# Will this change to a Trainium2 kernel pass its check?

The kernel runs 3 model parts in a row (falcon3, mt5d, qwen306) on the 8 cores of one Trainium2 chip. It is written with Tile and Bass and kept as a source tree under src/, which a build step joins into one file. The check builds it, runs it in the instruction-level simulator with the race detector on, and compares the outputs with a reference. The source before the change passes.

## The change

~~~diff
--- a/src/common/arena.py
+++ b/src/common/arena.py
@@ -6,8 +6,9 @@
 BANK = 2048
 ALIGN = 32
 class Buf:
-    def __init__(self, name, shape, dtype, first, last, rows=P):
+    def __init__(self, name, shape, dtype, first, last, rows=P, inside=None):
         self.name, self.shape, self.dtype, self.first, self.last, self.rows = name, shape, dtype, first, last, rows
+        self.inside = inside
     @property
     def nbytes(self):
         n = mybir.dt.size(self.dtype)
@@ -50,7 +51,8 @@
     def __init__(self, tc, stack, bufs):
         self.bufs = {b.name: b for b in bufs}
         assert len(self.bufs) == len(bufs), "two buffers share a name"
-        self.offsets = pack(bufs)
+        self.offsets = pack([b for b in bufs if not b.inside])
+        self.offsets.update({b.name: self.offsets[b.inside[0]] + b.inside[1] for b in bufs if b.inside})
         self.pool = stack.enter_context(tc.sbuf_pool(name="arena", bufs=1))
         self.psum = stack.enter_context(tc.psum_pool(name="banks", bufs=1))
         self.made, self.count = {}, 0
--- a/src/falcon3/down.py
+++ b/src/falcon3/down.py
@@ -1,4 +1,5 @@
 from src.common import dense
+from src.common.fill import gate
 from src.common.types import ALU, BF, F32, P, X
 from src.falcon3.config import CHUNKS, FIRST, MLP_LANES, NEXT_CHUNKS, source, width
 def chain_part(k):
@@ -19,6 +20,8 @@
     hids = dense.chunks(a[f"f.hid{lane}"])
     per = 512 // n
     for group in range(CHUNKS // per):
+        if (group + 1) * per > NEXT_CHUNKS:
+            yield from gate(k, "C1")
         ps = k.ps(1, [P, per, n], F32)
         for i in range(per):
             dense.turned(k, ps[:, i, :], a["f.w_dn"], hids, (per * group + i) * P)
--- a/src/falcon3/plan.py
+++ b/src/falcon3/plan.py
@@ -11,7 +11,7 @@
     "falcon3_w_up": (None, EVERY),
     "falcon3_w_down": (EVERY, None),
 }
-GU_LAST = ("C2", "C2", "C2", "C2")
+GU_LAST = ("C2", "C2", "C3", "C3")
 def bufs():
     out = [
         Buf("f.x", (2, WIDTH), BF, "in", "qkv"),
@@ -50,8 +50,8 @@
         n = width(i)
         out += [
             Buf(f"f.hid{i}", (HID_CHUNKS, n), BF, "C0" if i else "gu0", "C3" if i else "C2"),
-            Buf(f"f.part{i}", (CHUNKS, n), BF, "C2" if i else "C0", "C4" if i else "C3"),
-            Buf(f"f.parts{i}", (8, 2, n), BF, "C2" if i else "gu2", "C5" if i else "C3"),
+            Buf(f"f.part{i}", (CHUNKS, n), BF, "C2" if i else "C0", "C4" if i else "C2"),
+            Buf(f"f.parts{i}", (8, 2, n), BF, "C2" if i else "gu2", "C5" if i else "C2"),
             Buf(f"f.x2b{i}", (2, n), BF, "C1", "C5"),
             Buf(f"f.x2s{i}", (8, 2, n), BF, "C3" if i else "C1", "end"),
             Buf(f"f.y{i}", (WIDTH,), BF, "C5", "end", rows=n),
--- a/src/mt5d/plan.py
+++ b/src/mt5d/plan.py
@@ -8,13 +8,13 @@
 LATE = "C2"
 GATES = ("C2", "C3", "C4")
 def bufs():
-    out = [Buf(f"m.{w}", (CHUNKS, 128), BF, "C1" if w == "w_cq" else "gu0", "C1" if w in ("w_ck", "w_cv") else "end") for w in HEADS]
+    out = [Buf(f"m.{w}", (CHUNKS, 128), BF, "gu0" if w in HEADS[:3] else "C1", "C1" if w in ("w_ck", "w_cv") else "end") for w in HEADS]
     out += [
-        Buf("m.mem", (SOURCE // 128, 768), BF, "gu0", "C1"),
-        Buf("m.memT", (CHUNKS, SOURCE), BF, "C0", "C1"),
+        Buf("m.mem", (SOURCE // 128, 768), BF, "C1", "C1"),
+        Buf("m.memT", (CHUNKS, SOURCE), BF, "C1", "C1"),
         Buf("m.ckT", (SOURCE,), BF, "C0", "end"),
         Buf("m.cv", (SOURCE // 128, 128), BF, "C0", "end"),
-        Buf("m.w_o", (CHUNKS, 768), BF, "gu0", "end"),
+        Buf("m.w_o", (CHUNKS, 768), BF, "C1", "end"),
         Buf("m.w_co", (CHUNKS, 768), BF, LATE, "end"),
         Buf("m.w_gu", (2, CHUNKS, 256), BF, LATE, "end"),
         Buf("m.w_dn", (HID_CHUNKS, 768), BF, LATE, "end"),
@@ -55,11 +55,12 @@
 def memory(dst, k):
     return [(dst[:], k.ins["mt5d_mem"][:, :].rearrange("(t p) d -> p t d", p=128))]
 def loads():
-    head = {w: Load("C1" if w == "w_cq" else "gu0", f"m.{w}", head_columns(w)) for w in HEADS}
+    head = {w: Load("gu0" if w in HEADS[:3] else "C1", f"m.{w}", head_columns(w)) for w in HEADS}
     return [
-        *(head[w] for w in ("w_k", "w_q", "w_v", "w_ck", "w_cv")),
-        Load("gu0", "m.mem", memory),
-        Load("gu0", "m.w_o", rows("mt5d_w_o")),
+        *(head[w] for w in ("w_k", "w_q", "w_v")),
+        Load("C1", "m.mem", memory),
+        *(head[w] for w in ("w_ck", "w_cv")),
+        Load("C1", "m.w_o", rows("mt5d_w_o")),
         head["w_cq"],
         Load(LATE, "m.w_co", rows("mt5d_w_co")),
         Load(LATE, "m.w_gu", gate_up),
--- a/src/qwen306/attend.py
+++ b/src/qwen306/attend.py
@@ -7,7 +7,7 @@
     s = k.ps_wide(0, [P, keys], F32)
     for lo, hi in ((0, CACHE), (CACHE, keys)):
         for b in range(SEQS):
-            rhs = a["q.kT_past"][:, b, :] if lo == 0 else a["q.qkT"][:, 2, b : b + 1]
+            rhs = a[f"q.kT{b // 2}"][:, b % 2, :] if lo == 0 else a["q.qkT"][:, 2, b : b + 1]
             nc.tensor.matmul(s[:ROWS, lo:hi], lhsT=a["q.qz"][:, b, :], rhs=rhs, start=b == 0, stop=b == SEQS - 1)
     p = attention.softmax(k, s[:ROWS, :], ROWS, keys)
     yield 4.0, 2.0
--- a/src/qwen306/keys.py
+++ b/src/qwen306/keys.py
@@ -3,13 +3,13 @@
 from src.qwen306.config import BLOCKS, SCALE, SEQS
 def turn_cache(k):
     nc, a = k.nc, k.arena
-    for b in range(0, SEQS, 2):
+    for b in range(SEQS // 2):
         ps = k.ps(1, [P, 2, BLOCKS, P], BF)
         for i in range(2):
             for j in range(BLOCKS):
-                nc.tensor.transpose(ps[:, i, j, :], a["q.k_past"][:, b + i, j, :], k.c.ident[:])
-        out = a["q.kT_past"][:, b : b + 2, :].rearrange("p b (j c) -> p b j c", j=BLOCKS)
-        if b % 4:
+                nc.tensor.transpose(ps[:, i, j, :], a[f"q.k{b}"][:, i, j, :], k.c.ident[:])
+        out = a[f"q.kT{b}"][:].rearrange("p b (j c) -> p b j c", j=BLOCKS)
+        if b % 2:
             nc.vector.tensor_copy(out, ps[:])
         else:
             nc.scalar.copy(out, ps[:])
--- a/src/qwen306/plan.py
+++ b/src/qwen306/plan.py
@@ -13,11 +13,14 @@
     "qwen306_w_up": (None, EVERY),
     "qwen306_w_down": (EVERY, None),
 }
+PAIRS = SEQS // 2
+PAIR_BYTES = 2 * CACHE * 2
 def bufs():
     return [
-        Buf("q.k_past", (SEQS, BLOCKS, 128), BF, "C3", "C4"),
+        Buf("q.cache", (PAIRS + 1, 2 * CACHE), BF, "C3", "C5"),
+        *(Buf(f"q.k{i}", (2, BLOCKS, 128), BF, "C3", "C4", inside=("q.cache", PAIR_BYTES * (i + 1))) for i in range(PAIRS)),
+        *(Buf(f"q.kT{i}", (2, CACHE), BF, "C3", "C5", inside=("q.cache", PAIR_BYTES * i)) for i in range(PAIRS)),
         Buf("q.v_past", (SEQS, BLOCKS, 128), BF, "C4", "C5"),
-        Buf("q.kT_past", (SEQS, CACHE), BF, "C3", "C5"),
         Buf("q.w_q", (CHUNKS, 256), BF, "C3", "C4"),
         Buf("q.w_k", (CHUNKS, 128), BF, "C3", "C4"),
         Buf("q.w_v", (CHUNKS, 128), BF, "C3", "C4"),
@@ -50,11 +53,16 @@
         src = k.ins["qwen306_" + name][:, :, :, :].rearrange("b k (p j) e -> p (b k) j e", p=128)
         return [(dst[:, b : b + 8], src[:, b : b + 8]) for b in range(0, SEQS, 8)]
     return pairs
+def key_pair(i):
+    def pairs(dst, k):
+        src = k.ins["qwen306_k_past"][:, :, :, :].rearrange("b k (p j) e -> p (b k) j e", p=128)
+        return [(dst[:], src[:, 2 * i : 2 * i + 2])]
+    return pairs
 def gate_up(dst, k):
     return [(dst[:, i], k.ins[f"qwen306_w_{x}"][:, :].rearrange("(c p) n -> p c n", p=128)) for i, x in enumerate(("gate", "up"))]
 def loads():
     return [
-        Load("C3", "q.k_past", cache("k_past")),
+        *(Load("C3", f"q.k{i}", key_pair(i)) for i in range(PAIRS)),
         Load("C3", "q.w_k", rows("qwen306_w_k")),
         Load("C3", "q.w_q", rows("qwen306_w_q")),
         Load("C3", "q.w_v", rows("qwen306_w_v")),
--- a/src/schedule.py
+++ b/src/schedule.py
@@ -19,7 +19,7 @@
 from src.qwen306 import mlp as q_mlp
 from src.qwen306 import qkv as q_qkv
 LATENCY = 4.0
-SLOW = 10.0
+SLOW = 6.0
 def start(k):
     k.stream.enter("in")
     f_inputs.fetch(k)
@@ -54,13 +54,13 @@
         for n, _ in enumerate(f_mlp.part(k, 0, i, scales)):
             if i == 0 and n == 1:
                 scales[0] = f_wo.scales(k, 0)
-        if i == 2:
+        if i == 1:
             f_wo.project(k, 1)
 def lane_a(k):
     yield from f_down.parts(k, 0)
-    yield "dnA"
     yield 0, SLOW
     yield from f_down.total(k, 0)
+    yield "x2A"
     yield 0, SLOW
 def lane_b(k, scales):
     f_wo.normalise(k, 1)
@@ -107,8 +107,8 @@
     f_down.chain_part(k)
     k.c.make_pairs(k)
     q_keys.tables(k)
-    fill.add(then(m_memory.run(k), ["mem"]), "mem")
-    fill.add(then(lane_a(k), mt5_lane(k, 1)), "dnA", "self1")
+    fill.add(then(lane_a(k), mt5_lane(k, 1)), "x2A", "self1")
+    fill.add(then(late(k, "C1", m_memory.run(k)), ["mem"]), "mem")
     fill.add(then(lane_b(k, scales), mt5_lane(k, 2)), *(f"gu{i}" for i in range(PARTS)), "dnB")
     fill.add(then(late(k, "C3", q_keys.turn_cache(k)), ["keys"]), "keys")
     for lane in range(2):
@@ -125,12 +125,12 @@
     fill.chain(m_project.run(k, 0, a["m.w_o"], a["m.mixes0"], a["m.x0"], a["m.x1T0"], a["m.x1b0"]))
     fill.chain(m_cross.run(k, 0))
     fill.run(LATENCY)
-    fill.until("dnA", "gu0", "gu1", "gu2", "gu3")
+    fill.until("x2A", "gu0", "gu1")
     k.stream.enter("C3")
     fill.chain(m_project.run(k, 0, a["m.w_co"], a["m.cmixes0"], a["m.x1T0"], a["m.x2T0"], a["m.x2b0"]))
     fill.chain(m_mlp.run(k, 0))
     fill.run(LATENCY)
-    fill.until("dnB")
+    fill.until("gu2", "gu3", "dnB")
     k.stream.enter("C4")
     m_output.chain_total(k)
     fill.chain(q_qkv.run(k))
~~~

## Review

The change moves stage ranges of buffers, nests q.k and q.kT pairs inside q.cache, and reorders the gates in src/schedule.py. This read asks how src/schedule.py orders stages and lanes before the change.

~~~text
$ cat -n src/schedule.py | sed -n '1,80p'
1	from src.common import gains
2	from src.common.fill import Fill, gate
3	from src.falcon3 import attend as f_attend
4	from src.falcon3 import down as f_down
5	from src.falcon3 import inputs as f_inputs
6	from src.falcon3 import mlp as f_mlp
7	from src.falcon3 import qkv as f_qkv
8	from src.falcon3 import wo as f_wo
9	from src.falcon3.config import PARTS
10	from src.mt5d import cross as m_cross
11	from src.mt5d import memory as m_memory
12	from src.mt5d import mlp as m_mlp
13	from src.mt5d import output as m_output
14	from src.mt5d import project as m_project
15	from src.mt5d import selfattn as m_self
16	from src.mt5d.plan import GATES
17	from src.qwen306 import attend as q_attend
18	from src.qwen306 import keys as q_keys
19	from src.qwen306 import mlp as q_mlp
20	from src.qwen306 import qkv as q_qkv
21	LATENCY = 4.0
22	SLOW = 10.0
23	def start(k):
24	    k.stream.enter("in")
25	    f_inputs.fetch(k)
26	    k.c.load_tables(k)
27	    k.stream.enter("qkv")
28	    f_inputs.fetch_own(k)
29	    gains.load(k, "late", k.nc.gpsimd)
30	    gains.build(k, "early")
31	    f_inputs.normalise(k, 0)
32	    f_inputs.tables(k)
33	def falcon_attention(k):
34	    for name in "kq":
35	        f_qkv.turned(k, 0, name)
36	    p0 = f_attend.probabilities(k, 0)
37	    f_qkv.values(k, 0)
38	    f_inputs.normalise(k, 1)
39	    f_attend.mix(k, 0, p0)
40	    k.stream.enter("att")
41	    for name in "kq":
42	        f_qkv.turned(k, 1, name)
43	    f_qkv.values(k, 1)
44	    f_inputs.own_columns(k)
45	    gains.build(k, "late")
46	    f_wo.project(k, 0)
47	    k.stream.enter("wo")
48	    p1 = f_attend.probabilities(k, 1)
49	    f_attend.mix(k, 1, p1)
50	def falcon_mlp(k, scales):
51	    f_wo.normalise(k, 0)
52	    for i in range(PARTS):
53	        k.stream.enter(f"gu{i}")
54	        for n, _ in enumerate(f_mlp.part(k, 0, i, scales)):
55	            if i == 0 and n == 1:
56	                scales[0] = f_wo.scales(k, 0)
57	        if i == 2:
58	            f_wo.project(k, 1)
59	def lane_a(k):
60	    yield from f_down.parts(k, 0)
61	    yield "dnA"
62	    yield 0, SLOW
63	    yield from f_down.total(k, 0)
64	    yield 0, SLOW
65	def lane_b(k, scales):
66	    f_wo.normalise(k, 1)
67	    yield 0, 2.0
68	    scales[1] = f_wo.scales(k, 1)
69	    for i in range(PARTS):
70	        yield from f_mlp.part(k, 1, i, scales)
71	        yield f"gu{i}"
72	    yield 0, 2.0
73	    yield from f_down.parts(k, 1)
74	    yield "dnB"
75	    yield 0, SLOW
76	    yield from f_down.total(k, 1)
77	    yield 0, SLOW
78	def then(*gens):
79	    for g in gens:
80	        yield from g
~~~

This read asks how the second half of src/schedule.py enters stages C0 to C5 and what it waits for at each.

~~~text
$ cat -n src/schedule.py | sed -n '81,160p'
81	def mt5_lane(k, lane):
82	    a = k.arena
83	    yield from gate(k, GATES[0])
84	    m_memory.clear(k, lane)
85	    yield from m_self.run(k, lane)
86	    yield 0, SLOW
87	    yield f"self{lane}"
88	    yield from gate(k, GATES[1])
89	    yield from m_project.run(k, lane, a["m.w_o"], a[f"m.mixes{lane}"], m_self.source(k, lane), a[f"m.x1T{lane}"], a[f"m.x1b{lane}"])
90	    yield from m_cross.run(k, lane)
91	    yield 0, SLOW
92	    yield from gate(k, GATES[2])
93	    yield from m_project.run(k, lane, a["m.w_co"], a[f"m.cmixes{lane}"], a[f"m.x1T{lane}"], a[f"m.x2T{lane}"], a[f"m.x2b{lane}"])
94	    yield from m_mlp.run(k, lane)
95	    yield 0, SLOW
96	    yield from m_output.total(k, lane)
97	    yield from m_output.write(k, lane)
98	def late(k, step, gen):
99	    yield from gate(k, step)
100	    yield from gen
101	def run(k):
102	    a, fill, scales = k.arena, Fill(k), {}
103	    start(k)
104	    falcon_attention(k)
105	    falcon_mlp(k, scales)
106	    k.stream.enter("C0")
107	    f_down.chain_part(k)
108	    k.c.make_pairs(k)
109	    q_keys.tables(k)
110	    fill.add(then(m_memory.run(k), ["mem"]), "mem")
111	    fill.add(then(lane_a(k), mt5_lane(k, 1)), "dnA", "self1")
112	    fill.add(then(lane_b(k, scales), mt5_lane(k, 2)), *(f"gu{i}" for i in range(PARTS)), "dnB")
113	    fill.add(then(late(k, "C3", q_keys.turn_cache(k)), ["keys"]), "keys")
114	    for lane in range(2):
115	        fill.add(late(k, "C6", f_down.output(k, lane)))
116	    fill.add(late(k, "C5", m_output.write(k, 0)))
117	    fill.run(LATENCY)
118	    k.stream.enter("C1")
119	    m_memory.clear(k, 0)
120	    f_down.chain_total(k, a["m.x0"][:])
121	    fill.chain(m_self.run(k, 0))
122	    fill.run(LATENCY)
123	    fill.until("mem")
124	    k.stream.enter("C2")
125	    fill.chain(m_project.run(k, 0, a["m.w_o"], a["m.mixes0"], a["m.x0"], a["m.x1T0"], a["m.x1b0"]))
126	    fill.chain(m_cross.run(k, 0))
127	    fill.run(LATENCY)
128	    fill.until("dnA", "gu0", "gu1", "gu2", "gu3")
129	    k.stream.enter("C3")
130	    fill.chain(m_project.run(k, 0, a["m.w_co"], a["m.cmixes0"], a["m.x1T0"], a["m.x2T0"], a["m.x2b0"]))
131	    fill.chain(m_mlp.run(k, 0))
132	    fill.run(LATENCY)
133	    fill.until("dnB")
134	    k.stream.enter("C4")
135	    m_output.chain_total(k)
136	    fill.chain(q_qkv.run(k))
137	    fill.until("keys")
138	    k.stream.enter("C5")
139	    fill.chain(q_attend.run(k))
140	    fill.run(LATENCY)
141	    k.stream.enter("C6")
142	    fill.chain(q_mlp.hidden(k))
143	    fill.run(LATENCY)
144	    k.stream.enter("C7")
145	    q_mlp.output(k)
146	    fill.finish()
~~~

The change adds nested buffers to Buf and Arena. This read asks how src/common/arena.py packs buffers and hands out tiles from an offset.

~~~text
$ cat -n src/common/arena.py | sed -n '1,80p'
1	from random import Random
2	from concourse import mybir
3	from src.common.steps import WHEN
4	from src.common.types import P
5	LIMIT = 187 * 1024
6	BANK = 2048
7	ALIGN = 32
8	class Buf:
9	    def __init__(self, name, shape, dtype, first, last, rows=P):
10	        self.name, self.shape, self.dtype, self.first, self.last, self.rows = name, shape, dtype, first, last, rows
11	    @property
12	    def nbytes(self):
13	        n = mybir.dt.size(self.dtype)
14	        for d in self.shape:
15	            n *= d
16	        return -(-n // ALIGN) * ALIGN
17	def place(order):
18	    placed, top = [], 0
19	    for b in order:
20	        lo, hi = WHEN[b.first], WHEN[b.last]
21	        assert lo <= hi, b.name
22	        rivals = sorted((at, at + o.nbytes) for at, o in placed if WHEN[o.first] <= hi and lo <= WHEN[o.last])
23	        at = 0
24	        for start, end in rivals:
25	            if at + b.nbytes <= start:
26	                break
27	            at = max(at, end)
28	        placed.append((at, b))
29	        top = max(top, at + b.nbytes)
30	    return {b.name: at for at, b in placed}, top
31	def pack(bufs):
32	    rng, best = Random(7), (None, 1 << 30)
33	    for i in range(2000):
34	        spread = 0.02 * (i % 50)
35	        order = sorted(bufs, key=lambda b: -b.nbytes * (WHEN[b.last] - WHEN[b.first] + 1) ** (0.5 * (i % 3)) * rng.uniform(1 - spread, 1))
36	        offsets, top = place(order)
37	        if top < best[1]:
38	            best = offsets, top
39	        if top <= LIMIT:
40	            break
41	    assert best[1] <= LIMIT, f"the plan needs {best[1]} bytes a partition"
42	    return best[0]
43	class Ring:
44	    def __init__(self, *banks):
45	        self.banks, self.n = banks, 0
46	    def next(self):
47	        self.n += 1
48	        return self.banks[(self.n - 1) % len(self.banks)]
49	class Arena:
50	    def __init__(self, tc, stack, bufs):
51	        self.bufs = {b.name: b for b in bufs}
52	        assert len(self.bufs) == len(bufs), "two buffers share a name"
53	        self.offsets = pack(bufs)
54	        self.pool = stack.enter_context(tc.sbuf_pool(name="arena", bufs=1))
55	        self.psum = stack.enter_context(tc.psum_pool(name="banks", bufs=1))
56	        self.made, self.count = {}, 0
57	    def __getitem__(self, name):
58	        if name not in self.made:
59	            b = self.bufs[name]
60	            self.made[name] = self.pool.tile([b.rows, *b.shape], b.dtype, name=name.replace(".", "_"), tag=name, offset=self.offsets[name])
61	        return self.made[name]
62	    def bank(self, ring, shape, dtype, banks=1):
63	        i = ring.next() if isinstance(ring, Ring) else ring
64	        self.count += 1
65	        return self.psum.tile(list(shape), dtype, name=f"ps{self.count}", tag=f"bank{i}x{banks}", offset=i * BANK)
~~~

Arena.__getitem__ makes a tile on first use at its offset, and bytes come from WHEN ranges of Buf. Open hazards: nested q pairs, C1 starts of m.mem, m.w_o and m.memT, earlier f_wo.project for lane 1, the gate in down.py, GU_LAST at C3, the C2 ends of f.part0 and f.parts0. This read asks which falcon3 buffers start at which stage.

~~~text
$ cat -n src/falcon3/plan.py | sed -n '1,80p'
1	from src.common.arena import Buf
2	from src.common.stream import Load, rows
3	from src.common.types import BF, EVERY, F32
4	from src.falcon3.config import CHUNKS, FIRST, HID_CHUNKS, LANES, MLP_LANES, NEXT, NEXT_CHUNKS, PARTS, WIDTH, width
5	SHARDS = {
6	    "falcon3_w_q": (None, EVERY),
7	    "falcon3_w_k": (None, EVERY[:2]),
8	    "falcon3_w_v": (None, EVERY[:2]),
9	    "falcon3_w_o": (None, EVERY),
10	    "falcon3_w_gate": (None, EVERY),
11	    "falcon3_w_up": (None, EVERY),
12	    "falcon3_w_down": (EVERY, None),
13	}
14	GU_LAST = ("C2", "C2", "C2", "C2")
15	def bufs():
16	    out = [
17	        Buf("f.x", (2, WIDTH), BF, "in", "qkv"),
18	        Buf("f.junk", (WIDTH,), BF, "in", "qkv"),
19	        Buf("f.hT", (CHUNKS, 256), BF, "in", "qkv"),
20	        Buf("f.own", (2, 256), BF, "in", "att"),
21	        Buf("f.ownT", (2, 256), F32, "in", "gu2"),
22	        Buf("f.trig", (2, 2, 128), BF, "in", "in"),
23	        Buf("f.cos", (2, 256), F32, "in", "qkv"),
24	        Buf("f.sin", (2, 2, 256), F32, "in", "qkv"),
25	        Buf("f.w_k", (CHUNKS, 256), BF, "in", "qkv"),
26	        Buf("f.w_q", (CHUNKS, 256), BF, "in", "qkv"),
27	        Buf("f.w_v", (CHUNKS, 256), BF, "in", "qkv"),
28	        Buf("f.w_o", (CHUNKS, 256), BF, "in", "gu2"),
29	        Buf("f.w_dn", (HID_CHUNKS, WIDTH), BF, "wo", "C3"),
30	        Buf("f.kT", (2, 256), BF, "qkv", "att"),
31	        Buf("f.qT", (2, 256), BF, "qkv", "att"),
32	        Buf("f.v", (2, 256), BF, "qkv", "att"),
33	        Buf("f.partC", (NEXT_CHUNKS, FIRST), BF, "C0", "C1"),
34	        Buf("f.partsC", (8, NEXT_CHUNKS, FIRST), BF, "in", "C1"),
35	    ]
36	    for i in range(PARTS):
37	        out.append(Buf(f"f.gu{i}", (2, CHUNKS, 256), BF, ("in", "att", "wo", "wo")[i], GU_LAST[i]))
38	    for i, (lo, hi) in enumerate(LANES):
39	        n = hi - lo
40	        out += [
41	            Buf(f"f.mix{i}", (2, n), BF, "att", "wo"),
42	            Buf(f"f.mixes{i}", (CHUNKS, n), BF, "in", "gu2" if i else "wo"),
43	            Buf(f"f.x1T{i}", (2, n), F32, "wo", "C5"),
44	            Buf(f"f.x1b{i}", (2, n), BF, "wo", "C3" if i else "gu1"),
45	            Buf(f"f.x1s{i}", (CHUNKS, n), BF, "in", "C1"),
46	            Buf(f"f.sq{i}", (CHUNKS, n), BF, "C0" if i else "wo", "C1" if i else "gu2"),
47	            Buf(f"f.h{i}", (CHUNKS, n), BF, "C0" if i else "wo", GU_LAST[-1] if i else "gu3"),
48	        ]
49	    for i in range(len(MLP_LANES)):
50	        n = width(i)
51	        out += [
52	            Buf(f"f.hid{i}", (HID_CHUNKS, n), BF, "C0" if i else "gu0", "C3" if i else "C2"),
53	            Buf(f"f.part{i}", (CHUNKS, n), BF, "C2" if i else "C0", "C4" if i else "C3"),
54	            Buf(f"f.parts{i}", (8, 2, n), BF, "C2" if i else "gu2", "C5" if i else "C3"),
55	            Buf(f"f.x2b{i}", (2, n), BF, "C1", "C5"),
56	            Buf(f"f.x2s{i}", (8, 2, n), BF, "C3" if i else "C1", "end"),
57	            Buf(f"f.y{i}", (WIDTH,), BF, "C5", "end", rows=n),
58	        ]
59	    return out
60	def gate_up(part):
61	    def pairs(dst, k):
62	        cols = slice(part * 256, part * 256 + 256)
63	        views = [k.ins[f"falcon3_w_{x}"][:, :].rearrange("(c p) n -> p c n", p=128)[:, :, cols] for x in ("gate", "up")]
64	        return [(dst[:, i], v) for i, v in enumerate(views)]
65	    return pairs
66	def loads():
67	    out = [
68	        Load("qkv", "f.w_k", rows("falcon3_w_k")),
69	        Load("qkv", "f.w_q", rows("falcon3_w_q")),
70	        Load("qkv", "f.w_v", rows("falcon3_w_v")),
71	        Load("qkv", "f.w_o", rows("falcon3_w_o")),
72	    ]
73	    out += [Load(step, f"f.gu{i}", gate_up(i)) for i, step in enumerate(("qkv", "att", "wo", "wo"))]
74	    out.append(Load("wo", "f.w_dn", rows("falcon3_w_down", cols=(0, NEXT))))
75	    return out + [Load("C1", "f.w_dn", rows("falcon3_w_down", cols=(NEXT, WIDTH)))]
~~~

This call asks what src/common/fill.py holds for gate, Fill.add, Fill.until, Fill.chain and Fill.run.

~~~text
$ grep -rnE . src/common/fill.py
1:from src.common.steps import WHEN
2:class Fill:
3:    def __init__(self, k):
4:        self.k, self.now, self.threads, self.done, self.held = k, 0.0, [], set(), None
5:    def add(self, gen, *names):
6:        self.threads.append([gen, self.now, set(names)])
7:    def piece(self, thread):
8:        got = next(thread[0], None)
9:        self.held = thread if isinstance(got, tuple) and not got[1] else None
10:        if got is None:
11:            self.threads.remove(thread)
12:        elif isinstance(got, str):
13:            self.done.add(got)
14:        else:
15:            self.now += got[0]
16:            thread[1] = self.now + got[1]
17:    def run(self, us):
18:        end = self.now + us
19:        while self.now < end and self.threads:
20:            ready = [self.held] if self.held else [t for t in self.threads if t[1] <= self.now]
21:            if ready:
22:                self.piece(ready[0])
23:            else:
24:                self.now = min(end, min(t[1] for t in self.threads))
25:        self.now = max(self.now, end)
26:    def until(self, *names):
27:        for name in names:
28:            while name not in self.done:
29:                thread = self.held or next(t for t in self.threads if name in t[2])
30:                self.now = max(self.now, thread[1])
31:                self.piece(thread)
32:    def finish(self):
33:        while self.threads:
34:            self.run(1.0)
35:    def chain(self, gen):
36:        for cost, wait in gen:
37:            self.now += cost
38:            self.run(wait)
39:def gate(k, step):
40:    while WHEN[k.stream.step] < WHEN[step]:
(41 lines in all)
~~~

The diff adds a gate on C1 in src/falcon3/down.py before groups past NEXT_CHUNKS. This read asks what parts, total and output of that file read and write.

~~~text
$ cat -n src/falcon3/down.py | sed -n '1,80p'
1	from src.common import dense
2	from src.common.types import ALU, BF, F32, P, X
3	from src.falcon3.config import CHUNKS, FIRST, MLP_LANES, NEXT_CHUNKS, source, width
4	def chain_part(k):
5	    a = k.arena
6	    ps = k.ps(0, [P, NEXT_CHUNKS, FIRST], F32)
7	    hids = [x[:, 0:FIRST] for x in dense.chunks(a["f.hid0"])]
8	    for m in range(NEXT_CHUNKS):
9	        dense.turned(k, ps[:, m, :], a["f.w_dn"], hids, m * P)
10	    k.stream.hold(k.nc.vector.tensor_copy(a["f.partC"][:], ps[:]))
11	    k.ex.gather("f.partsC", "f.partC")
12	def chain_total(k, out):
13	    nc, a = k.nc, k.arena
14	    total = k.temp([P, NEXT_CHUNKS, FIRST], F32, "total")
15	    nc.vector.tensor_reduce(out=total[:], in_=a["f.partsC"][:].rearrange("p r c n -> p c n r"), axis=X, op=ALU.add)
16	    nc.vector.tensor_add(out, total[:], a["f.x1s0"][:, 0:NEXT_CHUNKS, 0:FIRST])
17	def parts(k, lane):
18	    nc, a, n = k.nc, k.arena, width(lane)
19	    hids = dense.chunks(a[f"f.hid{lane}"])
20	    per = 512 // n
21	    for group in range(CHUNKS // per):
22	        ps = k.ps(1, [P, per, n], F32)
23	        for i in range(per):
24	            dense.turned(k, ps[:, i, :], a["f.w_dn"], hids, (per * group + i) * P)
25	            yield n * 0.0048, 0
26	        out = a[f"f.part{lane}"][:, per * group : per * group + per, :]
27	        if group % 2:
28	            nc.vector.tensor_copy(out, ps[:])
29	        else:
30	            nc.scalar.copy(out, ps[:])
31	        yield 0, 0.1
32	    k.ex.scatter(f"f.parts{lane}", f"f.part{lane}")
33	def total(k, lane):
34	    nc, a, n = k.nc, k.arena, width(lane)
35	    src, tokens = source(lane)
36	    ps = k.ps(1, [P, 2, n], F32)
37	    for r in range(8):
38	        nc.tensor.matmul(ps[:], lhsT=k.c.ident[:], rhs=a[f"f.parts{lane}"][:, r], start=r == 0, stop=r == 7)
39	    nc.vector.tensor_add(a[f"f.x2b{lane}"][:], ps[:], a[f"f.x1T{src}"][:, :, tokens])
40	    k.ex.gather(f"f.x2s{lane}", f"f.x2b{lane}")
41	    yield n * 0.0087, 0.1
42	def output(k, lane):
43	    nc, a, n = k.nc, k.arena, width(lane)
44	    lo, hi = MLP_LANES[lane]
45	    x2 = a[f"f.x2s{lane}"][:].rearrange("p r c n -> p (r c) n")
46	    for half in range(2):
47	        ps = k.ps(1, [P, 8, P], BF)
48	        for c in range(8):
49	            nc.tensor.transpose(ps[:n, c, :], x2[:, 8 * half + c, :], k.c.ident[:])
50	        out = a[f"f.y{lane}"][:, 1024 * half : 1024 * half + 1024].rearrange("t (c e) -> t c e", c=8)
51	        if half:
52	            nc.vector.tensor_copy(out, ps[:n])
53	        else:
54	            nc.scalar.copy(out, ps[:n])
55	        yield 0.55, 0.1
56	    nc.sync.dma_start(out=k.outs[0][lo:hi, :], in_=a[f"f.y{lane}"][:])
~~~

Fill.until runs the named thread, and Fill.held keeps a thread whose tuple has a zero wait; line 41 was not in the listing. This read asks what pair gate yields, since a zero wait would hold a gated thread for ever.

~~~text
$ cat -n src/common/fill.py | sed -n '36,41p'
36	        for cost, wait in gen:
37	            self.now += cost
38	            self.run(wait)
39	def gate(k, step):
40	    while WHEN[k.stream.step] < WHEN[step]:
41	        yield 0, 0.5
~~~

gate yields a wait of 0.5, so a thread waiting at its gate is not held by Fill.piece. f_down.parts scatters f.parts and total gathers f.x2s. This read asks how src/common/exchange.py orders remote writes against the tiles of other cores and which semaphores it counts.

~~~text
$ cat -n src/common/exchange.py | sed -n '1,80p'
1	from src.common.types import CORES
2	ARRIVALS = 16
3	SENDS = 23
4	class Exchange:
5	    def __init__(self, k):
6	        self.k = k
7	        self.slots = iter(k.tc.take_collective_slots(SENDS))
8	    def send(self, to, out, mine, alone=False, **pattern):
9	        nc, arrived = self.k.nc, next(self.slots)
10	        nc.gpsimd.remote_dma_broadcast_einops(out, mine, remote_sem=arrived.sem, **pattern)
11	        nc.gpsimd.remote_wait_inc(arrived, ARRIVALS, acquire=[self.k.arena[to][:]], data_deps_only=not alone)
12	    def gather(self, to, what, mine=None, alone=False):
13	        mine = self.k.arena[what][:] if mine is None else mine
14	        self.send(to, flat(self.k.arena[to]), merge(mine), alone, repeat="R p f -> S p R f")
15	    def scatter(self, to, what):
16	        self.send(to, flat(self.k.arena[to]), flat(self.k.arena[what]), rearrange="R p S f -> S p R f")
17	def merge(ap):
18	    return ap if len(ap.shape) == 2 else ap.rearrange("p a b -> p (a b)")
19	def flat(tile):
20	    if len(tile.shape) == 4:
21	        return tile[:].rearrange("p r a b -> p r (a b)")
22	    if len(tile.shape) == 3 and tile.shape[1] != CORES:
23	        return tile[:].rearrange("p (r a) b -> p r (a b)", r=CORES)
24	    return tile[:]
~~~

Exchange.send is a broadcast and a remote_wait_inc on gpsimd with acquire; the receiver's tenancy is open. Nested buffers give two arena tiles the same bytes with separate tags. This call asks which documents describe overlapping tiles at a manual offset, their release and the waits on it.

~~~text
$ grep -rnE 'offset=|overlap|manual offset|fixed offset|remote_wait_inc' docs
(library or docs, not printed)
~~~

This call asks which lines of src send with gather, scatter or send.

~~~text
$ grep -rnE 'ex\.(gather|scatter|send)|\.hold\(|SEQS =|CACHE|BLOCKS =|PARTS =|NEXT|FIRST =|MLP_LANES|^LANES|tag_prefix' src
src/qwen306/config.py:1:SEQS = 16
src/qwen306/config.py:5:CACHE = 512
src/qwen306/config.py:6:BLOCKS = CACHE // 128
src/qwen306/mlp.py:27:    k.ex.gather("q.parts2", "q.part2")
src/qwen306/plan.py:4:from src.qwen306.config import BLOCKS, CACHE, CHUNKS, GROUP, HID, HID_CHUNKS, ROWS, SEQS
src/qwen306/plan.py:20:        Buf("q.kT_past", (SEQS, CACHE), BF, "C3", "C5"),
src/qwen306/attend.py:3:from src.qwen306.config import BLOCKS, CACHE, CHUNKS, GROUP, ROWS, SEQS
src/qwen306/attend.py:6:    keys = CACHE + 1
src/qwen306/attend.py:8:    for lo, hi in ((0, CACHE), (CACHE, keys)):
src/qwen306/attend.py:15:    nc.vector.tensor_scalar_mul(new[:ROWS, :], k.c.ident[:ROWS, :ROWS], p[:ROWS, CACHE : CACHE + 1])
src/qwen306/attend.py:30:    k.ex.gather("q.parts1", "q.part1")
src/mt5d/selfattn.py:3:from src.falcon3.config import MLP_LANES
src/mt5d/selfattn.py:10:    i, first = next((i, a) for i, (a, b) in enumerate(MLP_LANES) if a <= lo and hi <= b)
src/mt5d/selfattn.py:40:    k.ex.gather(f"m.mixes{lane}", f"m.mix{lane}")
src/mt5d/cross.py:14:    k.ex.gather(f"m.cmixes{lane}", f"m.cmix{lane}")
src/mt5d/config.py:1:LANES = ((0, 16), (16, 128), (128, 192))
src/mt5d/config.py:6:BLOCKS = tuple((i * 128, i * 128 + 128) for i in range(SOURCE // 128))
src/mt5d/mlp.py:22:        k.stream.hold(ready)
src/mt5d/mlp.py:23:    k.ex.gather(f"m.parts{lane}", f"m.part{lane}")
src/mt5d/heads.py:33:            k.stream.hold(ready)
src/falcon3/down.py:3:from src.falcon3.config import CHUNKS, FIRST, MLP_LANES, NEXT_CHUNKS, source, width
src/falcon3/down.py:6:    ps = k.ps(0, [P, NEXT_CHUNKS, FIRST], F32)
src/falcon3/down.py:8:    for m in range(NEXT_CHUNKS):
src/falcon3/down.py:10:    k.stream.hold(k.nc.vector.tensor_copy(a["f.partC"][:], ps[:]))
src/falcon3/down.py:11:    k.ex.gather("f.partsC", "f.partC")
src/falcon3/down.py:14:    total = k.temp([P, NEXT_CHUNKS, FIRST], F32, "total")
src/falcon3/down.py:16:    nc.vector.tensor_add(out, total[:], a["f.x1s0"][:, 0:NEXT_CHUNKS, 0:FIRST])
src/falcon3/down.py:32:    k.ex.scatter(f"f.parts{lane}", f"f.part{lane}")
src/falcon3/down.py:40:    k.ex.gather(f"f.x2s{lane}", f"f.x2b{lane}")
src/falcon3/down.py:44:    lo, hi = MLP_LANES[lane]
src/falcon3/config.py:1:LANES = ((0, 128), (128, 256))
src/falcon3/config.py:2:MLP_LANES = ((0, 128), (128, 256))
src/falcon3/config.py:10:PARTS = 4
src/falcon3/config.py:11:NEXT = 768
src/falcon3/config.py:12:NEXT_CHUNKS = NEXT // 128
src/falcon3/config.py:13:FIRST = 16
src/falcon3/config.py:16:    lo, hi = MLP_LANES[lane]
src/falcon3/config.py:19:    return MLP_LANES[lane][1] - MLP_LANES[lane][0]
src/falcon3/plan.py:4:from src.falcon3.config import CHUNKS, FIRST, HID_CHUNKS, LANES, MLP_LANES, NEXT, NEXT_CHUNKS, PARTS, WIDTH, width
src/falcon3/plan.py:33:        Buf("f.partC", (NEXT_CHUNKS, FIRST), BF, "C0", "C1"),
(48 lines in all)
~~~

The shown constants give groups of 512 // 128 = 4 chunks, with NEXT_CHUNKS 768 // 128 = 6, so the gate stands before the second group. The order of memory reuse by Tile is open. The docs search pointed to docs/trainium-docs/programming-models/02-tile.md line 48 on tiles with offsets. This read asks which waits Tile adds.

~~~text
$ cat -n docs/trainium-docs/programming-models/02-tile.md | sed -n '46,74p'
(library or docs, not printed)
~~~

The offset page says a first write waits for the last use of earlier tiles on its bytes. The nested pairs q.kT1 over q.k0 need the real order of reads. This read asks how src/qwen306/keys.py yields.

~~~text
$ cat -n src/qwen306/keys.py | sed -n '1,40p'
1	from src.common import gains
2	from src.common.types import ALU, BF, P
3	from src.qwen306.config import BLOCKS, SCALE, SEQS
4	def turn_cache(k):
5	    nc, a = k.nc, k.arena
6	    for b in range(0, SEQS, 2):
7	        ps = k.ps(1, [P, 2, BLOCKS, P], BF)
8	        for i in range(2):
9	            for j in range(BLOCKS):
10	                nc.tensor.transpose(ps[:, i, j, :], a["q.k_past"][:, b + i, j, :], k.c.ident[:])
11	        out = a["q.kT_past"][:, b : b + 2, :].rearrange("p b (j c) -> p b j c", j=BLOCKS)
12	        if b % 4:
13	            nc.vector.tensor_copy(out, ps[:])
14	        else:
15	            nc.scalar.copy(out, ps[:])
16	        yield 0.55, 0.1
17	def tables(k):
18	    nc, a = k.nc, k.arena
19	    same = a["q.same"]
20	    nc.gpsimd.memset(same[:], 0.0)
21	    for g in range(2):
22	        part = same[:, :, g * SEQS : g * SEQS + SEQS]
23	        nc.gpsimd.affine_select(out=part, in_=part, compare_op=ALU.not_equal, fill=1.0, base=0, pattern=[[1, SEQS], [-1, SEQS]], channel_multiplier=0)
24	    perm = a["q.perm"]
25	    for half in range(2):
26	        nc.vector.tensor_copy(perm[:, half * 64 : half * 64 + 64], k.c.ident[:, 64 - half * 64 : 128 - half * 64])
27	    cos, sin = (gains.columns(k, f"twice qwen306_{x}") for x in ("cos", "sin"))
28	    for i, (name, scale) in enumerate((("qn", SCALE), ("qn", SCALE), ("kn", 1.0))):
29	        own, other = gains.columns(k, f"qwen306_g_{name}"), gains.columns(k, f"swap qwen306_g_{name}")
30	        t = a["q.turn"]
31	        nc.vector.tensor_scalar(out=t[:, i, 0:1], in0=own, scalar1=cos, scalar2=scale, op0=ALU.mult, op1=ALU.mult)
32	        nc.vector.tensor_scalar(out=t[0:64, i, 1:2], in0=other[0:64], scalar1=sin[0:64], scalar2=-scale, op0=ALU.mult, op1=ALU.mult)
33	        nc.vector.tensor_scalar(out=t[64:128, i, 1:2], in0=other[64:128], scalar1=sin[64:128], scalar2=scale, op0=ALU.mult, op1=ALU.mult)
~~~

gpsimd blocking at a remote wait and the result of pack were not shown and are weighed as open. Does the changed kernel pass the check?

## Verdict

1. The change nests the key pairs, starts mt5d loads later, keeps f.gu2, f.gu3 and f.h1 to C3, and ends f.part0 and f.parts0 at C2.
2. Nested pairs: a pair has 2*512*2 = 2048 bytes. q.kT(i) shares bytes with q.k(i-1), transposed one piece earlier. 02-tile.md says that the first write waits for the earlier tile's last use. The copy reads PSUM, so no instruction reads and writes these bytes. Closed.
3. f.w_dn columns from 768 load at C1. Group 1 needs 8 > 6 chunks, so the gate stops it, before k.ps; it yields 0.5, so no thread is held. Closed.
4. Lifetimes: until "x2A" in C2 covers total(0), the reader of f.parts0; until gu2, gu3 and dnB in C3 covers f.gu2, f.gu3, f.h1.
5. Remote writes: f.parts1 may lie on m.mem or m.memT, ended at C1. until("mem") puts their reads before total(0), whose f.x2s0 gather precedes the f.parts1 scatter. That a Pool wait blocks later sends was not read: open, likely sound.
6. Packing: C3 gains f.gu2, f.gu3 and f.h1 but loses f.part0, f.parts0 and most of one key copy; C2 is unchanged. The pack result was not seen: open, likely fits. Weighed most, items 5 and 6 come out as a pass.

Forecast: passes.

## The check

~~~text
tile_stack_falcon3_mt5d_qwen306.py: 39 modules, 1373 lines
Relative error of output 0 in the simulator: 4.922e-03
Relative error of output 1 in the simulator: 7.880e-03
Relative error of output 2 in the simulator: 7.826e-03
1 passed
~~~

## What the pass rests on

The check passed, with relative errors of 4.922e-03, 7.880e-03 and 7.826e-03, so the changed kernel passes; that does not show why. The C1 gate in src/falcon3/down.py is chosen, since lane A now stands first in Fill. Is that gate what keeps the reads of f.w_dn behind its C1 load?

The gate on C1 in parts of src/falcon3/down.py holds lane A until the C1 load of f.w_dn columns from 768 is emitted. The memory thread, itself gated, no longer fills C0. Without the gate, group 0 costs 4 * 128 * 0.0048 = 2.4576, group 1 starts at 2.5576, and chunk 6 (columns 768 to 895) is emitted at 2.5576 + 2 * 0.6144 = 3.7864, before 4.0 ends C0. PE should then read f.w_dn bytes that no load has written: a bad read.

~~~diff
--- a/src/falcon3/down.py
+++ b/src/falcon3/down.py
@@ -20,8 +20,6 @@
     hids = dense.chunks(a[f"f.hid{lane}"])
     per = 512 // n
     for group in range(CHUNKS // per):
-        if (group + 1) * per > NEXT_CHUNKS:
-            yield from gate(k, "C1")
         ps = k.ps(1, [P, per, n], F32)
         for i in range(per):
             dense.turned(k, ps[:, i, :], a["f.w_dn"], hids, (per * group + i) * P)
~~~

Bad read: the simulator should stop at a PE matmul of parts in src/falcon3/down.py that reads uninitialized bytes of f_w_dn, in columns from 768, likely on all 8 workers, with no race report and no deadlock.

~~~text
tile_stack_falcon3_mt5d_qwen306.py: 39 modules, 1371 lines
E   concourse.bass_interp.WorkerFailure: Worker process crashed during simulation: 1 (exit code 1), 2 (exit code 1), 3 (exit code 1), 4 (exit code 1), 5 (exit code 1), 6 (exit code 1), 7 (exit code 1), 8 (exit code 1)
E   Worker 1 raised RuntimeError: Attempt to read data for sbuf tensor f_w_dn_518 (id: 60) accessed memory that's potentially conflicting with
E     - f_w_v_138 (debug: Some(OpDebugInfo(OpDebugInfoData { op_name: None, tensorizer_id: None, filename: Some("tile_stack_falcon3_mt5d_qwen306.py"), lineno: Some(79), bass_funcname: Some("common_arena__Arena.__getitem__"), kernel_name: Some("test_tile_stack_falcon3_mt5d_qwen306:timed_kernel"), 
E    [len(self.mem_ids) = 331]
E   caused by RuntimeError: in instruction I-4416: OpDebugInfo(OpDebugInfoData { op_name: None, tensorizer_id: None, filename: Some("tile_stack_falcon3_mt5d_qwen306.py"), lineno: Some(464), bass_funcname: Some("common_dense__turned"), kernel_name: Some("test_tile_stack_falcon3_mt5d_qwen306:timed_kernel"), 
E   (The other workers' errors are in this exception's `raised`, and on stderr.)
1 failed
~~~

## Why

In src/falcon3/down.py the gate on C1 stops parts before its second group, the first that reads f.w_dn columns from 768; src/falcon3/plan.py lists the load of those columns at C1. The changed kernel passed. With only the gate's two lines removed, all eight workers crashed, and worker 1 reported that a read of f_w_dn in dense.turned was potentially conflicting with f_w_v, a tile whose range in the plan ends at qkv. The message prints no columns; the hand count of C0 points to chunk 6. The runs do not isolate the nested key pairs, the new ends of f.part0 and f.parts0, or the remote writes.

Where a tile is loaded in two steps, compare each read's place with the load of its own columns: with the gate the kernel passed, and without it the read failed.

Read before the verdict: src/schedule.py:1-80, src/schedule.py:81-160, src/common/arena.py:1-80, src/falcon3/plan.py:1-80, src/falcon3/down.py:1-80, src/common/fill.py:36-41, src/common/exchange.py:1-80, docs/trainium-docs/programming-models/02-tile.md:46-74, src/qwen306/keys.py:1-40.
